# Will this change to a Trainium2 kernel pass its check?

The kernel runs 3 model parts in a row (internlm, longf, tinymoe) on the 8 cores of one Trainium2 chip. It is written with Tile and Bass and kept as a source tree under src/, which a build step joins into one file. The check builds it, runs it in the instruction-level simulator with the race detector on, and compares the outputs with a reference. The source before the change passes.

## The change

~~~diff
--- a/src/internlm/attend.py
+++ b/src/internlm/attend.py
@@ -1,5 +1,5 @@
 from src.common import softmax
-from src.internlm.config import GROUP, TILES
+from src.internlm.config import FIRST, GROUP, TILES
 def where(k, u):
     i, g = u // GROUP, u % GROUP
     if i < TILES - 1:
@@ -32,5 +32,9 @@
     softmax.mix_pe(k, u, k.bank[7][:, 0:128], [k.t.v[:, j] for j in range(i + 1)], [(k.s.ve, i + 1), (k.s.me, u)])
 def mixed_dve(k, u):
     i, g = u // GROUP, u % GROUP
-    softmax.mixed(k, u, k.bank[7][:, 0:128], k.t.mine[:, i, 128 * g : 128 * g + 128], k.nc.vector)
+    mix, mine = k.bank[7][:, 0:128], k.t.mine[:, i]
+    if i == 0:
+        softmax.mixed(k, u, mix.rearrange("e (q t) -> e q t", t=FIRST), mine.rearrange("e (q h t) -> e h q t", h=GROUP, t=FIRST)[:, g], k.nc.vector)
+    else:
+        softmax.mixed(k, u, mix, mine[:, 128 * g : 128 * g + 128], k.nc.vector)
 
--- a/src/internlm/config.py
+++ b/src/internlm/config.py
@@ -5,12 +5,11 @@
 SCALE = 0.088388348
 UNITS = TILES * GROUP
 FIRST = 32
-OWN = FIRST + 128
 RANGES = ((0, 384), (768, 640))
 BLOCKS = 8
-STEPS = ((0, 3, 0), (3, 6, 1), (6, 8, 1))
+STEPS = ((0, 3, 0), (3, 7, 1), (7, 8, 1))
 MIX0_IN, MIX1_IN = 8 * 2, 4 * 8 + 4 * 4
-MIX_OUT = 8 * 2 + 2 * 2 * 8 + 2 * 2 * 4
+MIX0_OUT, MIX1_OUT = 8 * 2, 2 * 2 * 8 + 2 * 2 * 4
 def block(ap, b):
     return ap[:, 0:384].rearrange("p (q b) -> p b q", b=3)[:, b] if b < 3 else ap[:, 128 * b : 128 * b + 128]
 def tile_of(rank):
--- a/src/internlm/deliver.py
+++ b/src/internlm/deliver.py
@@ -1,9 +1,10 @@
 from src.common.exchange import send
 from src.common.routes import CORES, EIGHT, IDS, rank, to_any
-from src.internlm.config import BLOCKS, FIRST, MIX_OUT, columns_of, tile_of
+from src.internlm.config import BLOCKS, FIRST, MIX1_OUT, columns_of, tile_of
+from src.internlm.gather import sent_first
 def pe(k):
     pe, t, s = k.nc.tensor, k.t, k.s
-    pe.wait_ge(s.ys, 4)
+    pe.wait_ge(s.ys, 3)
     pe.wait_ge(s.ge, 2)
     for src, bank, n in ((t.yT, 2, 128), (t.yT0, 3, FIRST)):
         for b in range(BLOCKS):
@@ -11,7 +12,8 @@
         last.then_inc(s.nt, 1)
 def act(k):
     a, t, s = k.nc.scalar, k.t, k.s
-    a.wait_ge(s.x1s, MIX_OUT)
+    a.wait_ge(s.x1s, MIX1_OUT)
+    sent_first(k, a)
     for n, (dst, bank, rows) in enumerate(((t.yn, 2, 128), (t.yn0, 3, FIRST))):
         a.wait_ge(s.nt, n + 1)
         src = k.bank16[bank][0:rows]
--- a/src/internlm/gather.py
+++ b/src/internlm/gather.py
@@ -1,21 +1,22 @@
 from src.common.exchange import send_all
 from src.common.routes import IDS, NEAR, order, rank
-from src.internlm.config import FIRST, GROUP, MIX_OUT, OWN, tile_of
+from src.internlm.config import FIRST, GROUP, MIX0_OUT, MIX1_OUT, tile_of
 def pool(k, i):
     g, t, s = k.nc.gpsimd, k.t, k.s
     for arm in g.switch_core_id(n=IDS):
         g.wait_ge(s.me, GROUP * (i + 1))
-        to, moves = t.mixT[:, rank(arm)], {}
-        for peer in order(rank(arm)):
-            if i == 0:
-                lo = FIRST * (tile_of(peer) - 1)
-                moves[peer] = [(to[:, h, 0:FIRST], t.mine[:, 0, 128 * h + lo : 128 * h + lo + FIRST], 0) for h in range(GROUP)]
-            elif i == tile_of(peer):
-                moves[peer] = [(to[:, h, FIRST:OWN], t.mine[:, i, 128 * h : 128 * h + 128], 0) for h in range(GROUP)]
-        if i:
-            send_all(g, arm, moves, s.x1r1, s.x1s)
-        else:
-            send_all(g, arm, moves, s.x1r0, s.x1s, NEAR, 16)
+        me = rank(arm)
+        to = t.mixT[:, me].rearrange("e h t -> e (h t)")
+        send_all(g, arm, {peer: [(to, t.mine[:, i], 0)] for peer in order(me) if i == tile_of(peer)}, s.x1r1, s.x1s)
+def first_pool(k):
+    g, t, s = k.nc.gpsimd, k.t, k.s
+    for arm in g.switch_core_id(n=IDS):
+        g.wait_ge(s.me, GROUP)
+        me = rank(arm)
+        to, mine = t.mixT0[:, me].rearrange("e h t -> e (h t)"), t.mine[:, 0].rearrange("e (q n) -> e q n", n=GROUP * FIRST)
+        send_all(g, arm, {peer: [(to, mine[:, tile_of(peer) - 1], 0)] for peer in order(me)}, s.x1r0, s.x1s0, NEAR, 8)
 def sent_pool(k):
-    k.nc.gpsimd.wait_ge(k.s.x1s, MIX_OUT)
+    k.nc.gpsimd.wait_ge(k.s.x1s, MIX1_OUT)
+def sent_first(k, engine):
+    engine.wait_ge(k.s.x1s0, MIX0_OUT)
 
--- a/src/internlm/output.py
+++ b/src/internlm/output.py
@@ -1,8 +1,10 @@
 from src.common.matmul import accumulate
-from src.internlm.config import CHUNKS, FIRST, MIX0_IN, MIX1_IN, OWN, STEPS, UNITS, block
+from src.internlm.config import BLOCKS, CHUNKS, FIRST, MIX0_IN, MIX1_IN, STEPS, UNITS, block
 def blocks(k, n):
     lo, hi, bank = STEPS[n]
-    return k.bank[bank][:, 0 : OWN * (hi - lo)].rearrange("p (b t) -> p b t", t=OWN)
+    return k.bank[bank][:, 0 : 128 * (hi - lo)].rearrange("p (b t) -> p b t", t=128)
+def first_blocks(k):
+    return k.bank[STEPS[2][2]][:, 128 : 128 + FIRST * BLOCKS].rearrange("p (b t) -> p b t", t=FIRST)
 def begin_pe(k, n):
     pe, t, s, y, (lo, hi, _) = k.nc.tensor, k.t, k.s, blocks(k, n), STEPS[n]
     if n == 0:
@@ -12,25 +14,30 @@
         k.stream.wait(pe, "wo_rest")
         pe.wait_ge(s.te, UNITS)
     else:
-        pe.wait_ge(s.ys, 3)
+        pe.wait_ge(s.ys, 2)
     for b in range(lo, hi):
-        pe.matmul(y[:, b - lo, 0:FIRST], block(t.xo0, b), t.ident[0:FIRST, 0:FIRST], start=b == lo, stop=False, skip_group_check=True)
-    for b in range(lo, hi):
-        pe.matmul(y[:, b - lo, FIRST:OWN], block(t.xo, b), t.ident, start=False, stop=False, skip_group_check=True)
+        pe.matmul(y[:, b - lo], block(t.xo, b), t.ident, start=b == lo, stop=False, skip_group_check=True)
     if n == 0:
-        pe.wait_ge(s.x1r0, MIX0_IN)
         pe.wait_ge(s.x1r1, MIX1_IN)
 def block_pe(k, n, b, first=0, end=CHUNKS):
     t, (lo, hi, _) = k.t, STEPS[n]
     pairs = ((block(t.wo[:, c], b), t.mixT[:, c // 2, c % 2]) for c in range(first, end))
     last = accumulate(k.nc.tensor, blocks(k, n)[:, b - lo], pairs, new=False, done=end == CHUNKS)
-    if b == hi - 1 and end == CHUNKS:
+    if n < 2 and b == hi - 1 and end == CHUNKS:
         last.then_inc(k.s.oo, 1)
+def first_pe(k):
+    pe, t, y = k.nc.tensor, k.t, first_blocks(k)
+    for b in range(BLOCKS):
+        pe.matmul(y[:, b], block(t.xo0, b), t.ident[0:FIRST, 0:FIRST], start=False, stop=False, skip_group_check=True)
+    pe.wait_ge(k.s.x1r0, MIX0_IN)
+    for b in range(BLOCKS):
+        last = accumulate(pe, y[:, b], ((block(t.wo[:, c], b), t.mixT0[:, c // 2, c % 2]) for c in range(CHUNKS)), new=False)
+    last.then_inc(k.s.oo, 1)
 def dve(k, n):
-    dve, t, y, (lo, hi, _) = k.nc.vector, k.t, blocks(k, n), STEPS[n]
+    dve, t, (lo, hi, _) = k.nc.vector, k.t, STEPS[n]
     dve.wait_ge(k.s.oo, n + 1)
-    own = dve.tensor_copy(t.yT[:, lo:hi], y[:, :, FIRST:OWN])
-    if n == 0:
-        own.then_inc(k.s.ys, 1)
-    dve.tensor_copy(t.yT0[:, lo:hi], y[:, :, 0:FIRST]).then_inc(k.s.ys, 1)
+    last = dve.tensor_copy(t.yT[:, lo:hi], blocks(k, n))
+    if n == 2:
+        last = dve.tensor_copy(t.yT0, first_blocks(k))
+    last.then_inc(k.s.ys, 1)
 
--- a/src/internlm/plan.py
+++ b/src/internlm/plan.py
@@ -11,11 +11,11 @@
     "yT": (R1 + 36992, (128, 8, 128), BF), "yT0": (R1 + 39040, (128, 8, 32), BF), "yn": (R1 + 39552, (128, 1024), BF), "yn0": (R1 + 30336, (32, 1024), BF),
     "junk": (R4, (128, 2048), BF),
     "x": (A, (128, 5, 2048), BF), "wq": (A + 20480, (128, 16, 256), BF), "wk": (A + 28672, (128, 16, 128), BF), "wv": (A + 32768, (128, 16, 128), BF),
-    "wo": (B, (128, 16, 1024), BF), "mixT": (B + 32768, (128, 8, 2, 160), BF),
+    "wo": (B, (128, 16, 1024), BF), "mixT": (B + 32768, (128, 8, 2, 128), BF), "mixT0": (B + 36864, (128, 8, 2, 32), BF),
 }
 LOCAL = "idl con sq tx xe acc rp ra ve kt ke sc mx ex rc nm pt te pv me oo ys nt nv".split()
 REMOTE = ["x1r0", "x1r1", "y0r"]
-SENT = ["x1s", "y0s"]
+SENT = ["x1s", "x1s0", "y0s"]
 def load(k):
     t, ins, load = k.t, k.ins, k.stream.load
     rows = lambda i: (t.x[:, i], ins["internlm_x"][128 * i : 128 * i + 128, :])
--- a/src/longf/attend.py
+++ b/src/longf/attend.py
@@ -11,7 +11,7 @@
     if u == FIRST_UNIT:
         free = [(k.s.ld, 2), (k.s.la, 2), (k.s.con, RANKED)]
     else:
-        free = {1: [], 2: [(k.s.ys, 2)]}.get(u - FIRST_UNIT, [(k.s.ex, u - 2)])
+        free = {1: [], 2: [(k.s.ys, 1)]}.get(u - FIRST_UNIT, [(k.s.ex, u - 2)])
     if u == FIRST_UNIT + HEADS:
         free = [*free, (k.s.x2h, HALO)]
     rows, b = slice(64 * (h % 2), 64 * (h % 2) + 64), h // 2
--- a/src/longf/handover.py
+++ b/src/longf/handover.py
@@ -23,6 +23,8 @@
         g.tensor_copy(t.lown, t.lx[:, l, :, :, lo : lo + 64]).then_inc(s.xl, 1)
 def out_sp(k):
     k.nc.sync.wait_ge(k.s.x2s, X_OUT)
+    k.nc.sync.wait_ge(k.s.x2r0, X_IN)
+    k.nc.sync.wait_ge(k.s.x2r1, X_IN)
 def halo_out_sp(k):
     k.nc.sync.wait_ge(k.s.x2hs, HALO)
 def sent_pool(k):
--- a/src/longf/mlp.py
+++ b/src/longf/mlp.py
@@ -50,7 +50,7 @@
     if q == 0:
         if tile == 0:
             pe.wait_ge(s.xf, 1)
-            pe.wait_ge(s.ys, 4)
+            pe.wait_ge(s.ys, 3)
             pe.wait_ge(s.gp, 3)
             k.stream.wait(pe, "bdown", "wd")
         for lo, hi in parts:
--- a/src/order/attention.py
+++ b/src/order/attention.py
@@ -11,6 +11,7 @@
     plan.load_rest(k)
     lplan.load_small(k)
     mplan.load_small(k)
+    mplan.load_pieces(k, 1, 2)
     k.here = k.nc.sync.partition_id() == 0
 def pe(k):
     warm.ones_pe(k, 8, 6)
@@ -141,7 +142,6 @@
         project.sums(k, 0, half, k.nc.gpsimd)
     for half in range(2):
         project.sums(k, 1, half, k.nc.gpsimd)
-    gather.pool(k, 0)
     for half in range(2):
         project.sums(k, 2, half, k.nc.gpsimd)
     gather.pool(k, 1)
--- a/src/order/longf.py
+++ b/src/order/longf.py
@@ -1,33 +1,34 @@
 from src.common import warm
+from src.internlm import gather
 from src.internlm import output as first
 from src.longf import attend, handover, plan, project, scatter
 from src.tinymoe import plan as mplan
 def sp(k):
     handover.out_sp(k)
-    mplan.load_pieces(k, 1, 3)
+    mplan.load_pieces(k, 2, 3)
     plan.load_output(k)
     mplan.load_pieces(k, 3, 4)
     plan.load_up(k)
 def pe(k):
     first.begin_pe(k, 1)
-    for b in (3, 4, 5):
+    for b in (3, 4, 5, 6):
         first.block_pe(k, 1, b)
-    warm.pe(k, 14, 6)
+    warm.pe(k, 10, 6)
     for n in range(2):
         project.pe(k, n)
     for u in (10, 11, 12):
         attend.scores_pe(k, u)
     first.begin_pe(k, 2)
     attend.turn_pe(k, 10)
-    first.block_pe(k, 2, 6, 0, 8)
+    first.block_pe(k, 2, 7, 0, 4)
     attend.turn_pe(k, 11)
     attend.mix_pe(k, 10)
-    first.block_pe(k, 2, 6, 8, 16)
+    first.block_pe(k, 2, 7, 4, 8)
     attend.turn_pe(k, 12)
     attend.mix_pe(k, 11)
-    first.block_pe(k, 2, 7, 0, 8)
+    first.block_pe(k, 2, 7, 8, 12)
     attend.mix_pe(k, 12)
-    first.block_pe(k, 2, 7, 8, 16)
+    first.block_pe(k, 2, 7, 12, 16)
     for u in (13, 14, 15):
         attend.scores_pe(k, u)
     attend.turn_pe(k, 13)
@@ -50,6 +51,7 @@
 def pool(k):
     handover.sent_pool(k)
     handover.halo_pool(k)
+    gather.first_pool(k)
     scatter.pool(k)
 PROGRAMS = (sp, pool, pe, act, dve)
 
--- a/src/order/mlp.py
+++ b/src/order/mlp.py
@@ -15,8 +15,8 @@
     enter.sent_sp(k)
 def pe(k):
     gates.pe(k)
+    first.first_pe(k)
     output.begin_pe(k)
-    warm.pe(k, 12, 6)
     output.pe(k)
     warm.pe(k, 3, 6)
     output.pair_pe(k)
~~~

## Review

The diff adds first_pe, which gives the third oo increment, to the part that src/order/mlp.py orders, after gates.pe. This first look follows from that hunk: in what order does each engine of src/order/mlp.py run its steps, and where does the vector engine reach the output copy with index 2 that first_pe must feed?

~~~text
$ cat -n src/order/mlp.py | sed -n '1,75p'
1	from src.common import warm
2	from src.internlm import deliver
3	from src.internlm import output as first
4	from src.longf import finish, mlp, output, parts, plan, scatter
5	from src.tinymoe import enter, gates
6	from src.tinymoe import plan as mplan
7	def sp(k):
8	    scatter.out_sp(k)
9	    plan.load_down(k)
10	    mplan.load_pieces(k, 4, 5)
11	    mlp.out_sp(k)
12	    mplan.load_pieces(k, 5, 7)
13	    parts.out_sp(k)
14	    mplan.load_pieces(k, 7, 8)
15	    enter.sent_sp(k)
16	def pe(k):
17	    gates.pe(k)
18	    output.begin_pe(k)
19	    warm.pe(k, 12, 6)
20	    output.pe(k)
21	    warm.pe(k, 3, 6)
22	    output.pair_pe(k)
23	    warm.pe(k, 7, 6)
24	    mlp.turn_pe(k)
25	    warm.pe(k, 26, 6)
26	    for q in range(3):
27	        mlp.up_pe(k, q)
28	    for tile in range(2):
29	        for q in range(3):
30	            mlp.down_pe(k, tile, q)
31	    deliver.pe(k)
32	    warm.pe(k, 16, 5)
33	    finish.pe(k)
34	    for _ in enter.owners(k.nc.tensor):
35	        warm.pe(k, 8, 5)
36	        enter.pair_pe(k)
37	        warm.pe(k, 3, 5)
38	        enter.pick_pe(k)
39	        warm.pe(k, 26, 5)
40	def act(k):
41	    output.act(k)
42	    k.nc.scalar.preload_act_table_set("gelu_apprx_tanh_and_others")
43	    for q in range(3):
44	        mlp.gelu_act(k, q)
45	    k.nc.scalar.preload_act_table_set("natural_log_exp_and_others")
46	    parts.copy_act(k)
47	    deliver.act(k)
48	    finish.act(k)
49	    for _ in enter.owners(k.nc.scalar):
50	        enter.squares_act(k)
51	        enter.rms_act(k)
52	def dve(k):
53	    first.dve(k, 2)
54	    gates.diagonal_dve(k)
55	    gates.dve(k)
56	    output.dve(k)
57	    mlp.turned_dve(k)
58	    output.rest_dve(k)
59	    parts.copy_dve(k)
60	    parts.add_dve(k)
61	    finish.dve(k)
62	    for _ in enter.owners(k.nc.vector):
63	        enter.scale_dve(k)
64	        enter.picked_dve(k)
65	def pool(k):
66	    mlp.share_pool(k)
67	    parts.pool(k, 0)
68	    parts.pool(k, 1)
69	    deliver.pool(k, range(3, 8))
70	    enter.pool(k)
71	    deliver.pool(k, range(3))
72	PROGRAMS = (sp, pool, pe, act, dve)
~~~

Lines 52 to 55 put first.dve(k, 2) ahead of gates.diagonal_dve and gates.dve on the vector engine, while line 17 puts gates.pe first on the tensor engine and the change sets first_pe behind it. This look follows from those lines: does gates.pe wait for anything that diagonal_dve or gates.dve signals, and which banks do the gates write?

~~~text
$ cat -n src/tinymoe/gates.py | sed -n '1,50p'
1	from src.common.types import ALU
2	from src.longf.config import FIRST_UNIT, UNITS
3	from src.tinymoe.config import EXPERTS, TOKENS
4	def diagonal_dve(k):
5	    dve, t, gp = k.nc.vector, k.t, k.s.gp
6	    k.stream.wait(dve, "gates")
7	    dve.wait_ge(k.s.idl, 16)
8	    dve.wait_ge(k.s.xl, 1)
9	    dve.tensor_copy(t.gtf, t.gt).then_inc(gp, 1)
10	    dve.wait_ge(gp, 1)
11	    for e in range(EXPERTS):
12	        last = dve.tensor_scalar(t.diag[:, e], t.ident[0:TOKENS, 0:TOKENS], t.gtf[:, e : e + 1], None, ALU.mult)
13	    last.then_inc(gp, 1)
14	def pe(k):
15	    pe, t, s = k.nc.tensor, k.t, k.s
16	    pe.wait_ge(s.gp, 2)
17	    pe.wait_ge(s.me, FIRST_UNIT + UNITS)
18	    pe.matmul(k.bank[7][:, 0 : EXPERTS * TOKENS], t.ones[0:TOKENS, :], t.diag.rearrange("t e u -> t (e u)"), start=True, stop=True).then_inc(s.gq, 1)
19	def dve(k):
20	    dve, t, s = k.nc.vector, k.t, k.s
21	    dve.wait_ge(s.gq, 1)
22	    dve.tensor_copy(t.gb.rearrange("p e t -> p (e t)"), k.bank[7][:, 0 : EXPERTS * TOKENS]).then_inc(s.gp, 1)
~~~

Line 16 shows that gates.pe waits for gp at 2, and lines 9 and 13 raise gp in diagonal_dve, which lines 53 and 54 of src/order/mlp.py place behind first.dve(k, 2). Lines 18 and 22 use bank 7. This look follows from those names: which other lines in src raise gp or oo, or call diagonal_dve or first_pe?

~~~text
$ grep -rnE '\bgp\b|\boo\b|diagonal_dve|first_pe|first\.dve|output\.dve|gates\.pe' src
src/tinymoe/gates.py:4:def diagonal_dve(k):
src/tinymoe/gates.py:5:    dve, t, gp = k.nc.vector, k.t, k.s.gp
src/tinymoe/gates.py:9:    dve.tensor_copy(t.gtf, t.gt).then_inc(gp, 1)
src/tinymoe/gates.py:10:    dve.wait_ge(gp, 1)
src/tinymoe/gates.py:13:    last.then_inc(gp, 1)
src/tinymoe/gates.py:16:    pe.wait_ge(s.gp, 2)
src/tinymoe/gates.py:22:    dve.tensor_copy(t.gb.rearrange("p e t -> p (e t)"), k.bank[7][:, 0 : EXPERTS * TOKENS]).then_inc(s.gp, 1)
src/tinymoe/plan.py:14:LOCAL = "gp gq rq xs hp hw hr hs mg mu sl sb hd dw yy pd pa sm su".split()
src/tinymoe/plan.py:27:        return [(s.oo, 3)]
src/internlm/output.py:28:        last.then_inc(k.s.oo, 1)
src/internlm/output.py:31:    dve.wait_ge(k.s.oo, n + 1)
src/internlm/plan.py:16:LOCAL = "idl con sq tx xe acc rp ra ve kt ke sc mx ex rc nm pt te pv me oo ys nt nv".split()
src/order/longf.py:44:    first.dve(k, 1)
src/order/mlp.py:17:    gates.pe(k)
src/order/mlp.py:53:    first.dve(k, 2)
src/order/mlp.py:54:    gates.diagonal_dve(k)
src/order/mlp.py:56:    output.dve(k)
src/order/attention.py:137:    output.dve(k, 0)
src/longf/mlp.py:54:            pe.wait_ge(s.gp, 3)
~~~

The first two reads show a possible circle: gates.pe waits for gp, and diagonal_dve stands behind first.dve(k, 2). This look follows from PROGRAMS in line 72 of src/order/mlp.py: which lines of src use PROGRAMS?

~~~text
$ grep -rnE 'PROGRAMS|order\.mlp|order import|critical|priority' src
src/main.py:21:    with k.tc.tile_critical(name=name, done=done):
src/schedule.py:1:from src.order import attention, experts, longf, mlp
src/schedule.py:3:    ("attention", attention.PROGRAMS, "go1", {}, ()),
src/schedule.py:4:    ("longf", longf.PROGRAMS, "go2", {}, ()),
src/schedule.py:5:    ("mlp", mlp.PROGRAMS, "go3", {}, ()),
src/schedule.py:6:    ("experts", experts.PROGRAMS, "go4", {"y2": "y2d"}, ()),
src/order/experts.py:36:PROGRAMS = (sp, pool, pe, act, dve)
src/order/longf.py:54:PROGRAMS = (sp, pool, pe, act, dve)
src/order/mlp.py:72:PROGRAMS = (sp, pool, pe, act, dve)
src/order/attention.py:156:PROGRAMS = (consts.act, sp, pool, pe, act, dve)
~~~

The greps show that oo is raised at line 28 of src/internlm/output.py alone in the old tree, gp only in gates.py, and src/main.py line 21 opens a critical block per phase. The hazards are a gp and oo circle, the mixT0 bytes, bank sharing by first_blocks, the moved x1s0 and xo0 reads, the ys counts and the load_pieces order. This look follows from line 21: how are the programs issued?

~~~text
$ cat -n src/main.py | sed -n '1,60p'
1	from contextlib import nullcontext
2	from types import SimpleNamespace
3	from src import schedule
4	from src.common import arena, consts, stream
5	from src.common.types import BF
6	from src.internlm import plan as internlm
7	from src.longf import plan as longf
8	from src.tinymoe import plan as tinymoe
9	EIGHT = ("core_a", "core_b", "hbm")
10	FOUR = ("core_b", "hbm")
11	def input_shard_spec():
12	    return {
13	        **{f"internlm_{n}": (None, EIGHT) for n in ("w_q", "w_k", "w_v")},
14	        **{f"longf_{n}": (None, FOUR) for n in ("w_q", "w_k", "w_v", "w_up")}, "longf_w_down": (FOUR, None),
15	        **{f"longf_{n}": (FOUR,) for n in ("b_q", "b_k", "b_v", "b_up")},
16	        **{f"tinymoe_{n}": (EIGHT, None, None) for n in ("w_gate", "w_up", "w_down")}, "tinymoe_gates": (None, EIGHT),
17	    }
18	def section(k, name, programs, begun, outputs):
19	    k.t.used.clear()
20	    done = {}
21	    with k.tc.tile_critical(name=name, done=done):
22	        if begun:
23	            k.nc.sync.nop().then_inc(begun, 1)
24	        for program in programs:
25	            program(k)
26	        if begun:
27	            done[begun, 1] = [k.every, *(k.t.tensors[n] for n in sorted(k.t.used - set(outputs)))]
28	        done.update({(sem, 1): [k.t.tensors[n]] for n, sem in outputs.items()})
29	def tile_stack_internlm_longf_tinymoe_kernel(tc, ins, outs):
30	    nc = tc.nc
31	    k = SimpleNamespace(nc=nc, tc=tc, ins=ins, outs=outs)
32	    k.stream = stream.Stream(nc, tc)
33	    k.t = arena.place(nc, {**consts.PLACES, **internlm.PLACES, **longf.PLACES, **tinymoe.PLACES})
34	    k.bank, k.bank16, k.every = arena.banks(nc)
35	    k.t.tensors["y0"] = nc.dram_tensor("y0_rows", list(outs[0].shape), BF)[:]
36	    sems = {n: tc.alloc_semaphore(n, fresh=True) for n in internlm.REMOTE + longf.REMOTE + tinymoe.REMOTE}
37	    sems |= {n: tc.alloc_semaphore(n) for n in internlm.LOCAL + longf.LOCAL + tinymoe.LOCAL + internlm.SENT + longf.SENT + tinymoe.SENT}
38	    sems |= {n: tc.alloc_semaphore(n) for n in schedule.SEMAPHORES}
39	    k.s = SimpleNamespace(**sems)
40	    y1 = outs[1].rearrange("(r t) (h n) -> h t r n", t=64, h=2)
41	    stores = {"y0": [(outs[0][:], k.t.y0)], "y1": [(y1[h], k.t.y1[64 * h : 64 * h + 64]) for h in range(2)], "y2": [(outs[2][:], k.t.y2)]}
42	    last = None
43	    for name, programs, begun, outputs, stored in schedule.SECTIONS:
44	        section(k, name, programs, begun and getattr(k.s, begun), {n: getattr(k.s, sem) for n, sem in outputs.items()})
45	        for out, src in (pair for n in stored for pair in stores[n]):
46	            with tc.issue_after(last.ins) if last else nullcontext():
47	                last = nc.sync.dma_start(out, src, cond=k.here)
~~~

The oo grep also pointed to line 27 of src/tinymoe/plan.py, where something waits for oo at 3, and the diff moves a part of load_pieces(k, 1, 3) from src/order/longf.py to src/order/attention.py, as load_pieces(k, 1, 2). This look follows from that line: which pieces carry which waits, and does the sync queue stand behind the later third oo increment?

~~~text
$ cat -n src/tinymoe/plan.py | sed -n '1,60p'
1	from src.common.arena import R1, R2, R4, SLOTS
2	from src.common.stream import SHORT
3	from src.common.types import BF, F32
4	from src.internlm.config import TILES
5	from src.tinymoe.config import CHUNKS, PIECES
6	PLACES = {
7	    "h": (R1 + 41600, (128, 3, 12, 32), BF), "y2": (R2 + 28288, (96, 1536), BF), "part": (R2 + 3712, (128, 12, 96), BF),
8	    "sg": (R2 + 19072, (128, 2, 4, 96), F32), "hid3": (R2 + 12928, (128, 2, 4, 96), BF),
9	    "got": (R4, (128, 8, 96), BF), "goth": (R4 + 1536, (64, 8, 96), BF), "gm": (R4 + 6400, (128, 12), BF), "gt": (R4 + 6432, (96, 5), BF),
10	    "gtf": (R4 + 6464, (96, 5), F32), "gb": (R4 + 6496, (128, 5, 96), F32), "xn": (R4 + 8416, (128, 384), BF), "hown": (R4 + 9184, (64, 12, 32), BF), "hx": (R1 + 14464, (64, 3, 12, 32), BF),
11	    "tb": (R4 + 9952, (96, 192), BF), "diag": (R2 + 3712, (96, 5, 96), BF),
12	    **{f"piece{j}": (SLOTS[j % len(SLOTS)], (128, 4, 1536) if kind == "down" else (128, 12, 512), BF) for j, (kind, _) in enumerate(PIECES)},
13	}
14	LOCAL = "gp gq rq xs hp hw hr hs mg mu sl sb hd dw yy pd pa sm su".split()
15	REMOTE = ["x5r", "x6r", "x7r"]
16	SENT = ["x5s", "x6s", "x7s"]
17	EARLY = 8
18	def room(k, j):
19	    s = k.s
20	    if j == 0:
21	        return [(s.tx, 6), (s.sq, 9)]
22	    if j < 3:
23	        return [(s.tx, 2 * TILES), (s.sq, 3 * TILES), (s.acc, TILES)]
24	    if j == 3:
25	        return [(s.pv, 10)]
26	    if j < 7:
27	        return [(s.oo, 3)]
28	    if j < 10:
29	        return [(s.lo, 1), (s.up, 3), (s.dn, 2)][: j - 6]
30	    return [(s.mg, 1), (s.mu, 1), (s.mg, 2), (s.mu, 2), (s.dw, 1)][j - 10 : j - 9]
31	def load_small(k):
32	    k.stream.load("gates", (k.t.gt, k.ins["tinymoe_gates"][:]))
33	    k.stream.load("gm", (k.t.gm, k.ins["tinymoe_g_m"].rearrange("(p c) -> p c", c=CHUNKS)))
34	def load_pieces(k, lo, hi):
35	    for j in range(lo, hi):
36	        kind, e = PIECES[j]
37	        dst, src = getattr(k.t, f"piece{j}"), k.ins["tinymoe_w_" + kind][e]
38	        if kind == "down":
39	            src, step = src.rearrange("(f p) n -> p f n", p=128), 1
40	        else:
41	            src, step = src.rearrange("(p c) n -> p c n", c=CHUNKS), 2 if j < EARLY else 4
42	        for sem, value in room(k, j):
43	            k.nc.sync.wait_ge(sem, value)
44	        k.stream.load(f"piece{j}", *((dst[:, c : c + step], src[:, c : c + step]) for c in range(0, dst.shape[1], step)), cut=SHORT // 2 if j == 0 else SHORT if j < EARLY else None)
~~~

The diff places mixT0 behind mixT at offset B plus 36864 and keeps wo and xo0 alive until first_pe in the mlp phase. This look follows from the plan.py hunk: where do the output tiles lie, and what do the lines of the plan say of their sizes?

~~~text
$ cat -n src/internlm/plan.py | sed -n '1,50p'
1	from src.common.arena import A, B, R1, R4
2	from src.common.routes import IDS, rank
3	from src.common.types import BF, F32
4	from src.internlm.config import CHUNKS, FIRST, TILES, columns_of, tile_of
5	PLACES = {
6	    "gain": (R1, (128, 16), BF), "cs": (R1 + 32, (128, 2, 5, 64), BF), "ssq": (R1 + 1312, (128, 8), F32), "rms": (R1 + 1344, (128, 8), F32),
7	    "lnv": (R1 + 1376, (128, 8), F32), "stat": (R1 + 1408, (128, 16, 4), F32), "rot": (R1 + 1664, (128, 2, 4, 3, 64), F32),
8	    "qk": (R1 + 7808, (128, 2, 3, 128), BF), "qkT": (R1 + 9344, (128, 3, 640), BF), "v": (R1 + 13184, (128, 5, 128), BF), "hT": (R1 + 14464, (128, 2, 16, 128), BF),
9	    "p": (R1 + 22656, (128, 2, 640), BF), "pn": (R1 + 25216, (128, 2, 640), BF), "pT": (R1 + 27776, (128, 2, 640), BF),
10	    "mine": (R1 + 30336, (128, 5, 256), BF), "xo": (R1 + 32896, (128, 1024), BF), "xo0": (R1 + 34944, (32, 1024), BF),
11	    "yT": (R1 + 36992, (128, 8, 128), BF), "yT0": (R1 + 39040, (128, 8, 32), BF), "yn": (R1 + 39552, (128, 1024), BF), "yn0": (R1 + 30336, (32, 1024), BF),
12	    "junk": (R4, (128, 2048), BF),
13	    "x": (A, (128, 5, 2048), BF), "wq": (A + 20480, (128, 16, 256), BF), "wk": (A + 28672, (128, 16, 128), BF), "wv": (A + 32768, (128, 16, 128), BF),
14	    "wo": (B, (128, 16, 1024), BF), "mixT": (B + 32768, (128, 8, 2, 160), BF),
15	}
16	LOCAL = "idl con sq tx xe acc rp ra ve kt ke sc mx ex rc nm pt te pv me oo ys nt nv".split()
17	REMOTE = ["x1r0", "x1r1", "y0r"]
18	SENT = ["x1s", "y0s"]
19	def load(k):
20	    t, ins, load = k.t, k.ins, k.stream.load
21	    rows = lambda i: (t.x[:, i], ins["internlm_x"][128 * i : 128 * i + 128, :])
22	    by_chunk = lambda n: ins["internlm_" + n].rearrange("(p c) n -> p c n", c=CHUNKS)
23	    half = lambda dst, n, h: (dst[:, 8 * h : 8 * h + 8], by_chunk(n)[:, 8 * h : 8 * h + 8])
24	    by_tile = lambda n: ins["internlm_" + n].rearrange("(i p) e -> p i e", p=128)
25	    load("x0", rows(0))
26	    load("gain", (t.gain, ins["internlm_g_a"].rearrange("(p c) -> p c", c=CHUNKS)))
27	    numbers = {w: k.stream.book(w, 2) for w in ("wk", "wv")}
28	    for h in range(2):
29	        for w in ("wk", "wv"):
30	            k.stream.start(numbers[w][h], *half(getattr(t, w), "w_" + w[1], h))
31	        if h == 0:
32	            load("x1", rows(1))
33	    load("wq", half(t.wq, "w_q", 0), half(t.wq, "w_q", 1))
34	    load("x2", rows(2))
35	    load("turn", (t.cs[:, 0], by_tile("cos")), (t.cs[:, 1], by_tile("sin")))
36	    for i in range(3, TILES):
37	        load(f"x{i}", rows(i))
38	def load_output(k):
39	    t, x, w = k.t, k.ins["internlm_x"], k.ins["internlm_w_o"].rearrange("(c p) n -> p c n", p=128)
40	    numbers = k.stream.book("xo", 4), k.stream.book("wo_first", 4)
41	    for arm in k.nc.sync.switch_core_id(n=IDS):
42	        me = rank(arm)
43	        rows = [(t.xo, 128 * tile_of(me), 128), (t.xo0, FIRST * (tile_of(me) - 1), FIRST)]
44	        own = [(dst[:, to : to + n], x[r : r + m, lo : lo + n]) for dst, r, m in rows for lo, to, n in columns_of(me)]
45	        lo, to, n = columns_of(me)[0]
46	        first = [(t.wo[:, c : c + 4, to : to + n], w[:, c : c + 4, lo : lo + n]) for c in range(0, CHUNKS, 4)]
47	        for j, part in zip((*numbers[0], *numbers[1]), (*own, *first)):
48	            k.stream.start(j, *part)
49	def load_rest(k):
50	    w, numbers = k.ins["internlm_w_o"].rearrange("(c p) n -> p c n", p=128), k.stream.book("wo_rest", 8)
~~~

The diff moves the wait of src/longf/attend.py on ys from 2 to 1 and leaves first.begin_pe(k, 2) amid the attention of src/order/longf.py. This look follows from that hunk: in the old order, what stands on the tensor engine around first.begin_pe(k, 2)?

~~~text
$ cat -n src/order/longf.py | sed -n '1,54p'
1	from src.common import warm
2	from src.internlm import output as first
3	from src.longf import attend, handover, plan, project, scatter
4	from src.tinymoe import plan as mplan
5	def sp(k):
6	    handover.out_sp(k)
7	    mplan.load_pieces(k, 1, 3)
8	    plan.load_output(k)
9	    mplan.load_pieces(k, 3, 4)
10	    plan.load_up(k)
11	def pe(k):
12	    first.begin_pe(k, 1)
13	    for b in (3, 4, 5):
14	        first.block_pe(k, 1, b)
15	    warm.pe(k, 14, 6)
16	    for n in range(2):
17	        project.pe(k, n)
18	    for u in (10, 11, 12):
19	        attend.scores_pe(k, u)
20	    first.begin_pe(k, 2)
21	    attend.turn_pe(k, 10)
22	    first.block_pe(k, 2, 6, 0, 8)
23	    attend.turn_pe(k, 11)
24	    attend.mix_pe(k, 10)
25	    first.block_pe(k, 2, 6, 8, 16)
26	    attend.turn_pe(k, 12)
27	    attend.mix_pe(k, 11)
28	    first.block_pe(k, 2, 7, 0, 8)
29	    attend.mix_pe(k, 12)
30	    first.block_pe(k, 2, 7, 8, 16)
31	    for u in (13, 14, 15):
32	        attend.scores_pe(k, u)
33	    attend.turn_pe(k, 13)
34	    for u in (14, 15):
35	        attend.turn_pe(k, u)
36	        attend.mix_pe(k, u - 1)
37	    attend.mix_pe(k, 15)
38	def act(k):
39	    for n in range(2):
40	        project.act(k, n)
41	    for step, u in zip("xxtxttxxtxtt", (10, 11, 10, 12, 11, 12, 13, 14, 13, 15, 14, 15)):
42	        (attend.exp_act if step == "x" else attend.turned_act)(k, u)
43	def dve(k):
44	    first.dve(k, 1)
45	    for n in range(2):
46	        project.dve(k, n)
47	    steps = {"m": attend.max_dve, "w": attend.weigh_dve, "o": attend.mixed_dve}
48	    for step, u in zip("mmwmwowoommwmwowoo", (10, 11, 10, 12, 11, 10, 12, 11, 12, 13, 14, 13, 15, 14, 13, 15, 14, 15)):
49	        steps[step](k, u)
50	def pool(k):
51	    handover.sent_pool(k)
52	    handover.halo_pool(k)
53	    scatter.pool(k)
54	PROGRAMS = (sp, pool, pe, act, dve)
~~~

Lines 24 and 25 of src/main.py issue each program whole, in order, so engine order is the written order. Lines 18 to 27 of tinymoe/plan.py give piece1 the waits on tx, sq and acc, and pieces 4 to 6 oo at 3. From the A and B of the plan: where does mixT0 lie?

~~~text
$ cat -n src/common/arena.py | sed -n '1,60p'
1	from src.common.types import BF, F32
2	CONST = 16512
3	R1 = CONST + 3136
4	R2 = R1 + 43904
5	R4 = R2 + 41504
6	A = R4 + 10336
7	PIECE = 12288
8	B = A + 3 * PIECE
9	C = B + 37888
10	assert C + 3 * PIECE <= 229344
11	SLOTS = [A, A + PIECE, A + 2 * PIECE, R1 + 1664, *(zone + n * PIECE for zone in (B, C) for n in range(3))]
12	BANKS = {
13	    0: "x transposed (chunks 0..7); scores of unit 8; internlm output, blocks 0..2; scores of longf unit 12; longf output and down; expert sum",
14	    1: "x transposed (chunks 8..15); q/k transposed of tiles 3, 4; scores of unit 8; weights of unit 9; scores of longf unit 13; internlm output, blocks 3..7; longf down; expert sum",
15	    2: "q/k/v, even tiles; scores of unit 9; longf k of tile 1; weights of odd longf units; longf up; y0 turned back; expert sum",
16	    3: "q/k/v, odd tiles; scores of unit 9; longf q/v of tile 1; mix of odd longf units; longf up; y0 of tile 0 turned back; gate, even",
17	    4: "q/k transposed of tiles 0..2, weights of a unit transposed; x1 transposed; norms; up, even",
18	    5: "scores, even units; longf k of tile 0; longf up; gate, odd",
19	    6: "scores, odd units; longf q/v of tile 0; longf down; up, odd",
20	    7: "mix of a unit; gates of the expert layer; longf down; rows of the expert layer (5 and 6 too)",
21	}
22	class Places:
23	    def __init__(self, tensors):
24	        self.tensors, self.used = tensors, set()
25	    def __getattr__(self, name):
26	        self.used.add(name)
27	        return self.tensors[name]
28	def place(nc, places):
29	    return Places({n: nc.alloc_sbuf_tensor_at(n, list(shape), dtype, offset=at)[:] for n, (at, shape, dtype) in places.items()})
30	def banks(nc):
31	    every = nc.alloc_psum_tensor("banks", [128, 8, 512], F32)
32	    return [every[:, b] for b in range(8)], [every[:, b].bitcast(BF) for b in range(8)], every[:]
~~~

Line 20 of src/order/longf.py shows that the step with index 2 begins in the middle of the attention units there. Whether mixT0 and xo0 share memory with longf tiles is open. From the handover hunk and load_small of the diff: which longf tiles lie at A, B and R1?

~~~text
$ cat -n src/longf/plan.py | sed -n '1,60p'
1	from src.common.arena import C, R2
2	from src.common.stream import SHORT
3	from src.common.types import BF, F32
4	from src.longf.config import B_K, B_Q, B_V, HALF
5	PLACES = {
6	    "q": (R2, (128, 2, 256), BF), "kk": (R2 + 1024, (128, 2, 384), BF), "vv": (R2 + 2560, (128, 3, 192), BF),
7	    "lx": (R2 + 3712, (128, 2, 2, 3, 128), BF), "lown": (R2 + 8320, (128, 2, 3, 64), BF), "lmix": (R2 + 9088, (64, 3, 256), BF),
8	    "mixo": (R2 + 10624, (128, 6, 64), BF), "tmp": (R2 + 11392, (128, 384), F32), "x1": (R2 + 12928, (128, 384), F32),
9	    "x1b": (R2 + 14464, (128, 384), BF), "x1T": (R2 + 15232, (128, 3, 2, 64), BF), "xg": (R2 + 16000, (128, 4, 3, 2, 64), BF), "hid": (R2 + 19072, (128, 6, 256), BF),
10	    "part2": (R2 + 22144, (128, 2, 768), BF), "got2": (R2 + 28288, (128, 4, 384), BF), "sum2": (R2 + 31360, (128, 2, 384), F32),
11	    "y1b": (R2 + 34432, (128, 384), BF), "rows": (R2 + 35200, (128, 1536), BF), "vec": (R2 + 38272, (128, 4, 384), BF),
12	    "bn": (R2 + 41408, (128, 6), F32), "mv": (R2 + 41440, (128, 2), F32),
13	    "ln": (R2 + 41472, (128, 8), F32),
14	    "wq2": (C, (128, 6, 192), BF), "wk2": (C + 2304, (128, 6, 192), BF), "wv2": (C + 4608, (128, 6, 192), BF), "wo2": (C + 6912, (128, 6, 768), BF),
15	    "wu": (C + 16128, (128, 6, 768), BF), "wd": (C + 25344, (128, 6, 768), BF), "y1": (R2 + 22144, (128, 8, 384), BF),
16	}
17	LOCAL = "lk lq ld la xl lo st pr rs ct xb xf xt xv up ge dn dc dd zz yb".split()
18	REMOTE = ["x2r0", "x2r1", "x2h", "x3r", "x4r", "x4b", "y1c", "y1r"]
19	SENT = ["x2s", "x2hs", "x3s", "x4s", "x4bs", "y1cs", "y1s"]
20	def load_heads(k):
21	    by_chunk = lambda n: k.ins["longf_" + n].rearrange("(h p c) n -> p h c n", h=2, c=3)
22	    heads = [(dst.rearrange("p (h c) n -> p h c n", h=2), by_chunk(n)) for dst, n in ((k.t.wq2, "w_q"), (k.t.wk2, "w_k"), (k.t.wv2, "w_v"))]
23	    k.stream.load("heads", *heads)
24	    k.stream.load("biases", *((k.t.rows[64:65, at : at + 192], k.ins["longf_" + n][:].unsqueeze(0)) for at, n in ((B_V, "b_v"), (B_Q, "b_q"), (B_K, "b_k"))))
25	def load_small(k):
26	    t, ins = k.t, k.ins
27	    row = lambda n, lo, hi: ins["longf_" + n][lo:hi].unsqueeze(0)
28	    half = lambda n, h: row(n, HALF * h, HALF * h + HALF).to_broadcast([64, HALF])
29	    k.stream.load("bo", (t.rows[0:1, 768:1536], row("b_o", 0, 768)))
30	    k.stream.load("vec", *((t.vec[64 * h : 64 * h + 64, j], half(n, h)) for j, n in enumerate(("g_a", "b_a", "g_m", "b_m")) for h in range(2)))
31	    k.stream.load("bup", (t.rows[0:1, 0:768], row("b_up", 0, 768)))
32	    k.stream.load("bdown", (t.rows[32:33, 0:768], row("b_down", 0, 768)))
33	def load_rows(k, name, dst, source):
34	    src = k.ins["longf_" + source].rearrange("(c p) n -> p c n", p=128)
35	    k.stream.load(name, *((dst[:, c], src[:, c]) for c in range(6)), cut=SHORT)
36	def load_output(k):
37	    load_rows(k, "wo2", k.t.wo2, "w_o")
38	def load_up(k):
39	    load_rows(k, "wu", k.t.wu, "w_up")
40	def load_down(k):
41	    load_rows(k, "wd", k.t.wd, "w_down")
~~~

The diff adds two waits on x2r0 and x2r1 to out_sp in src/longf/handover.py and diagonal_dve waits for xl, which that hunk's context raises. From that hunk: which engine signals xl, and does this depend on first_pe?

~~~text
$ cat -n src/longf/handover.py | sed -n '1,40p'
1	from src.common.exchange import send_all
2	from src.common.routes import IDS, NEAR, order, rank
3	from src.internlm.config import tile_of
4	from src.longf.config import HALO, LOCAL_TILE, LOCAL_TOKEN, X_IN, X_OUT
5	def pool(k):
6	    g, t, s = k.nc.gpsimd, k.t, k.s
7	    for arm in g.switch_core_id(n=IDS):
8	        g.wait_ge(s.ys, 1)
9	        me = rank(arm)
10	        l = LOCAL_TILE[me // 4][tile_of(me)]
11	        send_all(g, arm, {peer: [(t.lx[:, l, me % 2], t.yT[:, 0:3], 0)] for peer in order(me)[::2]}, getattr(s, f"x2r{l}"), s.x2s, NEAR)
12	def halo_pool(k):
13	    g, t, s = k.nc.gpsimd, k.t, k.s
14	    for arm in g.switch_core_id(n=IDS):
15	        g.wait_ge(s.ld, 1)
16	        g.wait_ge(s.la, 1)
17	        me = rank(arm)
18	        inner = [(t.kk[:, 0, 256:384], t.kk[:, 0, 128:256], 0), (t.kk[0:64, 1, 256:384], t.kk[0:64, 1, 128:256], 0), (t.vv[:, 2], t.vv[:, 1], 0)]
19	        send_all(g, arm, {me ^ 4: inner}, s.x2h, s.x2hs)
20	        g.wait_ge(s.x2r0, X_IN)
21	        g.wait_ge(s.x2r1, X_IN)
22	        l, lo = divmod(LOCAL_TOKEN[me], 128)
23	        g.tensor_copy(t.lown, t.lx[:, l, :, :, lo : lo + 64]).then_inc(s.xl, 1)
24	def out_sp(k):
25	    k.nc.sync.wait_ge(k.s.x2s, X_OUT)
26	def halo_out_sp(k):
27	    k.nc.sync.wait_ge(k.s.x2hs, HALO)
28	def sent_pool(k):
29	    k.nc.gpsimd.wait_ge(k.s.x2s, X_OUT)
~~~

The handover lines show xl raised on the pool engine at line 23, without first_pe. The arena puts mixT0 at B+36864 to B+37888, where C begins. Its bank list gives scores of longf unit 13 bank 1, where step 2 lies. From the ys hunk in longf/attend.py: which bank do units 12 to 15 take, and under which waits?

~~~text
$ cat -n src/longf/attend.py | sed -n '1,60p'
1	from src.common import softmax
2	from src.common.consts import RANKED
3	from src.longf.config import FIRST_UNIT, HALO, HEADS
4	def where(u):
5	    t, h = divmod(u - FIRST_UNIT, HEADS)
6	    return t, h, 256 + 128 * t
7	def scores_bank(k, u):
8	    return k.bank[(5, 6, 0)[(u - FIRST_UNIT) % 3]]
9	def scores_pe(k, u):
10	    t, h, n = where(u)
11	    if u == FIRST_UNIT:
12	        free = [(k.s.ld, 2), (k.s.la, 2), (k.s.con, RANKED)]
13	    else:
14	        free = {1: [], 2: [(k.s.ys, 2)]}.get(u - FIRST_UNIT, [(k.s.ex, u - 2)])
15	    if u == FIRST_UNIT + HEADS:
16	        free = [*free, (k.s.x2h, HALO)]
17	    rows, b = slice(64 * (h % 2), 64 * (h % 2) + 64), h // 2
18	    masks = [(k.t.near, 128)] if t == 0 else [(k.t.far, 0), (k.t.near, 256)]
19	    softmax.scores_pe(k, u, scores_bank(k, u), [(k.t.q[rows, b, 128 * t : 128 * t + 128], k.t.kk[rows, b, 0:n], 0)], masks, free)
20	def max_dve(k, u):
21	    softmax.max_dve(k, u, scores_bank(k, u), where(u)[2])
22	def exp_act(k, u):
23	    softmax.exp_act(k, u, scores_bank(k, u), where(u)[2])
24	def weigh_dve(k, u):
25	    softmax.weigh_dve(k, u, where(u)[2])
26	def turn_pe(k, u):
27	    softmax.turn_pe(k, u, where(u)[2], k.bank16[4 - 2 * (u % 2)], [(k.s.te, u - 1)])
28	def turned_act(k, u):
29	    softmax.turned(k, u, where(u)[2], k.bank16[4 - 2 * (u % 2)], k.nc.scalar)
30	def mix_bank(k, u):
31	    return k.bank[7 - 4 * (u % 2)][0:64, 0:128]
32	def mix_pe(k, u):
33	    t, h, n = where(u)
34	    softmax.mix_pe(k, u, mix_bank(k, u), [k.t.vv[:, j, 64 * h : 64 * h + 64] for j in range(n // 128)], [(k.s.me, max(u - 1, FIRST_UNIT))])
35	def mixed_dve(k, u):
36	    t, h, n = where(u)
37	    softmax.mixed(k, u, mix_bank(k, u), k.t.lmix[:, h, 128 * t : 128 * t + 128], k.nc.vector)
~~~

Units 10 to 15 take banks 5, 6 and 0 (line 8), so bank 1 is not used for their scores; unit 12 waits for ys, and one increment now marks bank 0 read. Line 16 of gates.py and lines 53 and 54 of src/order/mlp.py still form the circle. Does the check stop on that circle of waits?

## Verdict

1. The change takes the third oo increment out of block_pe for step 2 and puts it in first_pe, behind gates.pe on the tensor engine. Before, block 7 raised oo in the longf phase (src/order/longf.py:30), so first.dve(k, 2) could run first in the mlp phase.
2. Circle: gates.pe waits for gp at 2 (gates.py:16). The grep of src shows gp raised only at gates.py:9, 13 and 22; the first two are in diagonal_dve, and line 22 stands behind the wait of line 21 for gq, from gates.pe itself. diagonal_dve follows first.dve(k, 2) (src/order/mlp.py:53-54), which waits for oo at 3. That comes from first_pe, behind gates.pe. src/main.py:24-25 issues programs in written order, and the change leaves the vector order alone. This hazard fires.
3. Memory: mixT takes 8*2*128*2 = 4096 bytes from B+32768, mixT0 8*2*32*2 = 1024 from B+36864, ending at C = B+37888. The memory hazard is closed. Pieces 4 to 6 still wait for oo at 3 (tinymoe/plan.py:27).
4. Bank 0: unit 12 waits for ys at 1, the single increment of step 0. Bank 1 takes no longf scores (longf/attend.py:8). The hazard of banks 0 and 1 is closed.
5. Open: the early piece1 load, the x1s0 counts and the start flags of bank 1. They weigh less than the certain circle in step 2.

Forecast: deadlock.

## The check

~~~text
tile_stack_internlm_longf_tinymoe.py: 44 modules, 1606 lines
E   concourse.bass_interp.DeadlockException: Deadlock detected!
Core 7 deadlocked waiting for Sem161 (st), sem=0 is_ge 4 in I-16736
Core 7 deadlocked waiting for Sem176 (gp), sem=0 is_ge 2 in I-13045
Core 7 deadlocked waiting for Sem151 (oo), sem=2 is_ge 3 in I-17179
Core 7 deadlocked waiting for Sem168 (xv), sem=0 is_ge 1 in I-10766:  PL RemoteDMAHostgenTriggerAnt wait:S[xv]>=1 out=[dt.bfloat16@timed_kernel/xg_147_set+87168:[[1536, 4], [1, 384]], dt.bfloat16@timed_kernel/xg_147_set+1152:[[1536, 4], [1, 384]], dt.bfloat16@timed_kernel/xg_147_set+13440:[[1536, 4], [1, 384]], dt.bfloat16@timed_kernel/xg_147_set+25728:[[1536, 4], [1, 384]], dt.bfloat16@timed_kernel/xg_147_set+38016:[[1536, 4], [1, 384]], dt.bfloat16@timed_kernel/xg_147_set+
Core 7 deadlocked waiting for Sem151 (oo), sem=2 is_ge 3 in I-10537
(cores stuck: [0, 1, 2, 3, 4, 5, 6, 7]; every core's waits and its program are in check.log)
1 failed
~~~

## Finding the cause

The check stopped: the core 7 list names gp at 0 against 2 and oo at 2 against 3, which fits the circle. diag shares R2+3712 with lx, so putting diagonal_dve ahead of first.dve drops the oo wait in front of it. From those places: which lines read lx?

~~~text
$ grep -rnE '\blx\b|t\.part\b|t\.diag\b|\.gb\b|\.gtf\b' src
src/tinymoe/gates.py:9:    dve.tensor_copy(t.gtf, t.gt).then_inc(gp, 1)
src/tinymoe/gates.py:12:        last = dve.tensor_scalar(t.diag[:, e], t.ident[0:TOKENS, 0:TOKENS], t.gtf[:, e : e + 1], None, ALU.mult)
src/tinymoe/gates.py:18:    pe.matmul(k.bank[7][:, 0 : EXPERTS * TOKENS], t.ones[0:TOKENS, :], t.diag.rearrange("t e u -> t (e u)"), start=True, stop=True).then_inc(s.gq, 1)
src/tinymoe/gates.py:22:    dve.tensor_copy(t.gb.rearrange("p e t -> p (e t)"), k.bank[7][:, 0 : EXPERTS * TOKENS]).then_inc(s.gp, 1)
src/tinymoe/experts.py:32:    gate = t.gb[:, e].unsqueeze(1).to_broadcast([128, BLOCKS, TOKENS])
src/tinymoe/reduce.py:9:    (engine.tensor_copy if dve else engine.copy)(k.t.part[:, 3 * g : 3 * g + 3].rearrange("p b t -> p (b t)"), group(k, g)).then_inc(k.s.pd if dve else k.s.pa, 1)
src/tinymoe/reduce.py:18:                moves[2 * n + odd] = [(t.got[:, me], t.part[:, whole], 0), (t.goth[:, me], t.part[lo : lo + 64, 3 * n + 1], 0)]
src/longf/handover.py:11:        send_all(g, arm, {peer: [(t.lx[:, l, me % 2], t.yT[:, 0:3], 0)] for peer in order(me)[::2]}, getattr(s, f"x2r{l}"), s.x2s, NEAR)
src/longf/handover.py:23:        g.tensor_copy(t.lown, t.lx[:, l, :, :, lo : lo + 64]).then_inc(s.xl, 1)
src/longf/project.py:18:    x = [t.lx[:, l, c // 3, c % 3] for c in range(CHUNKS)]
src/longf/plan.py:7:    "lx": (R2 + 3712, (128, 2, 2, 3, 128), BF), "lown": (R2 + 8320, (128, 2, 3, 64), BF), "lmix": (R2 + 9088, (64, 3, 256), BF),
~~~

A cure that moves diagonal_dve forward leaves it behind the mixed step of unit 15. From the call at lines 34 and 37 of src/longf/attend.py: what does softmax.mixed wait for, and what does mix_pe raise?

~~~text
$ grep -rnE 'def |wait_ge|then_inc' src/common/softmax.py
3:def scores_pe(k, u, s, parts, masks, free):
6:        pe.wait_ge(sem, value)
10:    last.then_inc(k.s.sc, 1)
11:def max_dve(k, u, s, n):
12:    k.nc.vector.wait_ge(k.s.sc, u + 1)
13:    k.nc.vector.tensor_reduce(k.t.stat[:, u, 0:1], s[:, 0:n], X, ALU.max, negate=True).then_inc(k.s.mx, 1)
14:def exp_act(k, u, s, n):
17:        act.wait_ge(k.s.nm, u - 1)
18:    act.wait_ge(k.s.mx, u + 1)
19:    act.activation(k.t.p[:, u % 2, 0:n], s[:, 0:n], ACT.Exp, bias=k.t.stat[:, u, 0:1], accum_out=k.t.stat[:, u, 1:2]).then_inc(k.s.ex, 1)
20:def weigh_dve(k, u, n):
22:    dve.wait_ge(k.s.ex, u + 1)
23:    dve.reciprocal(k.t.stat[:, u, 2:3], k.t.stat[:, u, 1:2]).then_inc(k.s.rc, 1)
25:        dve.wait_ge(k.s.pt, u - 1)
26:    dve.wait_ge(k.s.rc, u + 1)
27:    dve.tensor_scalar(k.t.pn[:, u % 2, 0:n], k.t.p[:, u % 2, 0:n], k.t.stat[:, u, 2:3], None, ALU.mult).then_inc(k.s.nm, 1)
28:def turn_pe(k, u, n, bank, free):
31:        pe.wait_ge(sem, value)
32:    pe.wait_ge(k.s.nm, u + 1)
35:    last.then_inc(k.s.pt, 1)
36:def turned(k, u, n, bank, engine):
38:        engine.wait_ge(k.s.pv, u - 1)
39:    engine.wait_ge(k.s.pt, u + 1)
41:    copy(k.t.pT[:, u % 2, 0:n], bank[:, 0:n]).then_inc(k.s.te, 1)
42:def mix_pe(k, u, mix, values, free):
45:        pe.wait_ge(sem, value)
46:    pe.wait_ge(k.s.te, u + 1)
47:    accumulate(pe, mix, ((v, k.t.pT[:, u % 2, 128 * j : 128 * j + 128]) for j, v in enumerate(values))).then_inc(k.s.pv, 1)
48:def mixed(k, u, mix, dst, engine):
49:    engine.wait_ge(k.s.pv, u + 1)
51:    copy(dst, mix).then_inc(k.s.me, 1)
~~~

The greps answer that lx is read at src/longf/project.py:18 and src/longf/handover.py:23, and that mixed waits for pv at u+1 (softmax.py:49), which mix_pe raises behind those projections on the tensor engine. So diag over lx stays ordered by pv and xl. Does the kernel pass once the gate steps precede first.dve?

The message names gp at 0 against 2, oo at 2 against 3, and on core 7 two waiters for oo. gates.pe (src/tinymoe/gates.py:16) heads the tensor engine in the mlp phase and waits for the two gp increments of diagonal_dve. On the vector engine diagonal_dve stands behind first.dve(k, 2) (src/order/mlp.py:53-54), which waits for oo at 3 (src/internlm/output.py). The third oo increment now comes from first_pe, which the change placed behind gates.pe; before, block 7 gave it in the longf phase. Each engine thus waits for a step that stands behind the other's wait. The waiters for st and xv likely stall downstream of this circle. The line that set it off is the insertion of first.first_pe(k) after gates.pe(k), with the vector order left as it was.

~~~diff
--- a/src/order/mlp.py
+++ b/src/order/mlp.py
@@ -50,9 +50,9 @@
         enter.squares_act(k)
         enter.rms_act(k)
 def dve(k):
-    first.dve(k, 2)
     gates.diagonal_dve(k)
     gates.dve(k)
+    first.dve(k, 2)
     output.dve(k)
     mlp.turned_dve(k)
     output.rest_dve(k)
~~~

The kernel likely passes: diagonal_dve raises gp to 2, gates.pe runs, first_pe raises oo to 3, and first.dve copies the output. The flags of bank 1 and the early load of piece1 were not followed to their end, so a later failure there remains possible.

~~~text
tile_stack_internlm_longf_tinymoe.py: 44 modules, 1606 lines
Relative error of output 0 in the simulator: 3.439e-03
Relative error of output 1 in the simulator: 5.694e-03
Relative error of output 2 in the simulator: 6.913e-03
1 passed
~~~

The fix was run again with one part left out at a time (lines of the changed kernel):
- src/order/mlp.py:53: needed; without it: E   concourse.bass_interp.DeadlockException: Deadlock detected!
- src/order/mlp.py:56: needed; without it: E   concourse.bass_interp.DeadlockException: Deadlock detected!

## Why

In the mlp phase, gates.pe (src/tinymoe/gates.py) makes the tensor engine wait for gp at 2, which diagonal_dve raises on the vector engine. The change put first_pe, which now gives the third oo increment, behind gates.pe, while first.dve(k, 2), which waits for oo at 3, stayed ahead of diagonal_dve. The failing run showed gp at 0 and oo at 2. With first.dve moved behind gates.dve, the kernel passed; with it left at line 53 as well, it deadlocked again. The runs do not isolate whether moving it only behind diagonal_dve would do, nor how the st and xv waits arose. The third oo increment ahead of gates.pe held with first.dve ahead of diagonal_dve; behind gates.pe, it failed with that vector order and held with first.dve after both gate steps.

Read before the verdict: src/order/mlp.py:1-75, src/tinymoe/gates.py:1-50, src/main.py:1-60, src/tinymoe/plan.py:1-60, src/internlm/plan.py:1-50, src/order/longf.py:1-54, src/common/arena.py:1-60, src/longf/plan.py:1-60, src/longf/handover.py:1-40, src/longf/attend.py:1-60.
